# Will this change to a Trainium2 kernel pass its check?

The kernel runs 3 model parts in a row (qwen306, citri, f5) on the 8 cores of one Trainium2 chip. It is written with Tile and Bass and kept as a source tree under src/, which a build step joins into one file. The check builds it, runs it in the instruction-level simulator with the race detector on, and compares the outputs with a reference. The source before the change passes.

## The change

~~~diff
--- a/src/citri/config.py
+++ b/src/citri/config.py
@@ -7,6 +7,6 @@
 B_AT = (74, 72)
 POSITIONS = 640
 EPS = 1e-6
-WARM = {"halo": 7, "gelu": 8, "gate": (5, 6)}
+WARM = {"halo": 7, "gelu": 8, "pool": 8, "gate": (5, 6)}
 EDGE = 52
 
--- a/src/citri/gate.py
+++ b/src/citri/gate.py
@@ -1,55 +1,42 @@
 from concourse import mybir
 from src.citri.halo import blank_outside
-from src.common.mm import blocks, chain, cols
+from src.citri.mix import y_of
+from src.common.mm import chain, cols
 from src.common.order import Section
 from src.common.warm import warm
 from src.f5 import setup as f5
-from src.citri.config import COLS, CT, HT, POSITIONS, WARM
+from src.citri.config import COLS, CT, POSITIONS, WARM
 ALU, ACT, AX = mybir.AluOpType, mybir.ActivationFunctionType, mybir.AxisListType
-def down(k, s, b, half):
-    t, n = k.t, COLS[b]
+def biased(k, s, b, half):
+    n = COLS[b]
     for i in range(3 * half, 3 * half + 3):
-        w = [k.stream.use(s, f"cdown{b}{j}")[0].t for j in range(3)]
-        m = chain(s, cols(k.arena.bank(half), i % 3, n), [(cols(blocks(w[kk // 4], 4)[:, kk % 4, :], i), t["hid"][:, kk, 0:n]) for kk in range(HT)])
-    return s.pe(m)
-def biased(k, s, b, half, done):
-    n = COLS[b]
-    s.act.need(done)
-    for i in range(3 * half, 3 * half + 3):
-        y = cols(k.arena.bank(half), i % 3, n)
-        m = s.act(k.nc.scalar.activation(k.t["yb"][:, i, 0:n], y, ACT.Identity, bias=k.consts.col(f"b_down{b}", i)))
-    s.ends_at(m, k.arena.psum[0])
-    return blank_outside(k, s, m, 3 * half) if b == 0 else m
-def gate(k, b, fill, during=None, behind=None):
+        m = s.act(k.nc.scalar.activation(k.t["yb"][:, i, 0:n], y_of(k, b, i, n), ACT.Identity, bias=k.consts.col(f"b_down{b}", i)))
+    s.ends_at(m, k.arena.psum[0], k.arena.psum[1])
+    return m
+def gate(k, b, fill, during, behind=None):
     nc, t, c, ar = k.nc, k.t, k.consts, k.arena
     n = COLS[b]
     with Section(k, f"citri_gate{b}") as s:
+        y = [biased(k, s, b, half) for half in range(2)]
+        s.sp.need(y[0])
+        k.stream.pump(s, fill)
+        half = s.dve(nc.vector.tensor_scalar(out=t["lsh"][:, b, :], in0=c.span(f"ls{b}"), scalar1=0.5, scalar2=None, op0=ALU.mult))
         if b == 0:
-            f5.silu_cond(k, s)
-        y0 = down(k, s, b, 0)
-        if during:
-            during(s)
+            y = [blank_outside(k, s, y[i], 3 * i) for i in range(2)]
+        keep = during(s)
+        warm(k, s, WARM["pool"], 4)
         total = m = s.dve(nc.vector.tensor_reduce(out=t["pool"][:], in_=t["parts"][:].rearrange("p r f -> p f r"), axis=AX.X, op=ALU.add))
         s.dve.need(m)
         m = s.dve(nc.vector.scalar_tensor_tensor(out=t["pool16"][:], in0=t["pool"][:], scalar=1.0 / POSITIONS, in1=c.span(f"b_down{b}"), op0=ALU.mult, op1=ALU.add))
-        half = s.dve(nc.vector.tensor_scalar(out=t["lsh"][:, b, :], in0=c.span(f"ls{b}"), scalar1=0.5, scalar2=None, op0=ALU.mult))
         w, _ = k.stream.use(s, f"cse{b}")
         s.pe.need(m)
         z = ar.bank(7)[0:96, 0:1]
         s.dve.need(s.pe(chain(s, z, [(cols(w.t, i, 96), t["pool16"][:, i : i + 1]) for i in range(CT)])))
         m = s.dve(nc.vector.tensor_scalar(out=t["z16"][0:96, :], in0=z, scalar1=c.col(f"b_sq{b}")[0:96, :], scalar2=0.0, op0=ALU.add, op1=ALU.max))
-        y = [biased(k, s, b, 0, y0)]
-        y1 = down(k, s, b, 1)
         s.pe.need(m)
         for i in range(CT):
             m = nc.tensor.matmul(ar.bank(7)[:, 8 + i : 9 + i], w.t[0:96, 576 + 128 * i : 704 + 128 * i], t["z16"][0:96, :], start=True, stop=True)
         last = s.pe(m)
-        for j in range(3):
-            k.stream.free(s, f"cdown{b}{j}", y1)
-        s.ends_at(y1, t["hid"])
-        s.sp.need(total)
-        k.stream.pump(s, fill)
-        mod = f5.modulate(k, s, 5, None) if b == 0 else None
         warm(k, s, WARM["gate"][b], 4)
         s.dve.need(last)
         ex = m = s.dve(nc.vector.tensor_tensor(out=t["gate"][:], in0=ar.bank(7)[:, 8:14], in1=c.span(f"b_ex{b}"), op=ALU.add))
@@ -57,12 +44,9 @@
         m = s.act(nc.scalar.activation(t["gate"][:], t["gate"][:], ACT.Tanh, scale=0.5))
         s.dve.need(m, half)
         m = s.dve(nc.vector.scalar_tensor_tensor(out=t["gate"][:], in0=t["gate"][:], scalar=1.0, in1=t["lsh"][:, b, :], op0=ALU.add, op1=ALU.mult))
-        s.dve.need(m)
+        s.dve.need(m, *y)
         for fine in (False, True) if b == 0 else (False,):
             for i in range(CT):
-                if i == 3 and not fine:
-                    y.append(biased(k, s, b, 1, y1))
-                s.dve.need(y[i // 3])
                 x = t["xc0"][:, i, 2 : 2 + n] if b == 0 else t["x1"][:, i, 2 : 2 + n]
                 out = t["x1"][:, i, 0:n] if fine else t[f"xc1{i}"][:, 0:n] if b == 0 else t["y1T"][:, i, :]
                 x1 = s.dve(nc.vector.scalar_tensor_tensor(out=out, in0=t["yb"][:, i, 0:n], scalar=t["gate"][:, i : i + 1], in1=x, op0=ALU.mult, op1=ALU.add))
@@ -70,8 +54,8 @@
                     s.ends_at(x1, t[f"xc1{i}"])
                 if behind:
                     behind(s, i, x1)
-        if b == 0:
-            s.ends_at(f5.keep(k, s, 5, mod), ar.psum[2])
+        if keep:
+            keep()
         k.stream.free(s, f"cse{b}", last)
         s.ends_at(ex, ar.psum[3])
         s.ends_at(x1, *(t[x] for x in ("pool", "pool16", "lsh", "z16", "gate", "yb", "x1")), c.cols[1], c.cols[2])
--- a/src/citri/mix.py
+++ b/src/citri/mix.py
@@ -11,10 +11,13 @@
     for i in range(10 * part, 10 * part + 10):
         m = s.dve(k.nc.vector.tensor_scalar(out=k.t[f"dg{b}"][:, i, :], in0=k.consts.ident[:], scalar1=k.consts.col(f"taps{b}", i), scalar2=None, op0=ALU.mult))
     s.ends_at(m, k.t[f"dg{b}"], k.consts.cols[1], k.consts.ident)
-def mix(k, b, fill, x):
-    block(k, b, fill)
+def mix(k, b, x):
+    block(k, b)
     x.all_gather((k.t["parts"][:], k.t["part"][:], "R p f -> S p R f"))
-def block(k, b, fill):
+def y_of(k, b, i, n):
+    at = (COLS[b] + 1) * (i // 3)
+    return k.arena.bank(i % 3)[:, at : at + n]
+def block(k, b):
     nc, t, c, ar = k.nc, k.t, k.consts, k.arena
     n, dg = COLS[b], k.t[f"dg{b}"]
     xc = [t[f"xc1{i}"] for i in range(CT)] if b else [t["xc0"][:, i, :] for i in range(CT)]
@@ -26,8 +29,6 @@
             own = own_columns(k, s)
             warm(k, s, WARM["halo"], 4)
             s.pe.need(own)
-            s.sp.need(own)
-            k.stream.pump(s, fill)
         wide = lambda i: c.cols16[:, tap + i : tap + i + 1].to_broadcast([128, 128])
         m = chain(s, ar.bank(2)[:, 0:n], [(wide(j * CT + i), xc[i][:, j : j + n]) for i in range(CT) for j in range(TAPS)])
         s.act.need(s.pe(m))
@@ -74,12 +75,15 @@
         s.ends_at(spreaded, ar.psum[1])
         up.append(s.pe(project(2, range(1, 4))))
         warm(k, s, WARM["gelu"], 7)
-        gelu, sums = [], []
+        gelu, summed = [], []
+        own = [(at, t["sums"][:, e]) for e, at in enumerate((slice(A_AT[b], A_AT[b] + 64), slice(B_AT[b], B_AT[b] + 16)))]
         def total(g):
+            four = slice(4 * g, 4 * g + 4)
             s.dve.need(gelu[g])
-            for e, (at, w0) in enumerate(((A_AT[b], 64), (B_AT[b], 16))):
-                m = s.dve(nc.vector.tensor_reduce(out=t["sums"][:, e, 4 * g : 4 * g + 4], in_=t["hid"][:, 4 * g : 4 * g + 4, at : at + w0], axis=AX.X, op=ALU.add))
-            sums.append(m)
+            for at, sums in own:
+                m = s.dve(nc.vector.tensor_reduce(out=sums[:, four], in_=t["hid"][:, four, at], axis=AX.X, op=ALU.add))
+            s.dve.need(m)
+            summed.append(s.dve(nc.vector.tensor_tensor(out=t["hid"][:, four, n], in0=own[0][1][:, four], in1=own[1][1][:, four], op=ALU.add)))
         for g in range(3):
             if g:
                 biased.append(bias(g))
@@ -96,24 +100,32 @@
                 total(g - 1)
         s.ends_at(m, t["rstd"], t["bias"])
         total(2)
-        s.dve.need(*sums)
-        m = s.dve(nc.vector.tensor_tensor(out=t["sums16"][:], in0=t["sums"][:, 0, :], in1=t["sums"][:, 1, :], op=ALU.add))
         downs = [k.stream.use(s, f"cdown{b}{j}") for j in range(3)]
-        s.pe.need(m, *[x for _, x in downs])
-        for i in range(CT):
-            pairs = [(cols(blocks(downs[kk // 4][0].t, 4)[:, kk % 4, :], i), t["sums16"][:, kk : kk + 1]) for kk in range(HT)]
-            m = chain(s, ar.bank(7)[:, i : i + 1], pairs)
-        s.dve.need(s.pe(m))
-        pooled = s.dve(nc.vector.tensor_copy(t["part"][:], ar.bank(7)[:, 0:CT]))
+        def down(i, k0=0, k1=HT):
+            for kk in range(k0, k1, 4):
+                s.pe.need(summed[kk // 4], downs[kk // 4][1])
+            pairs = [(cols(blocks(downs[kk // 4][0].t, 4)[:, kk % 4, :], i), t["hid"][:, kk, 0 : n + 1]) for kk in range(k0, k1)]
+            return chain(s, y_of(k, b, i, n + 1), pairs, first=not k0, more=k1 < HT)
+        for k0 in range(0, HT, 4):
+            for i in range(3):
+                down(i, k0, k0 + 4)
+        for i in range(3, CT):
+            m = down(i)
+        done = s.pe(m)
+        s.dve.need(done)
+        for bank, banks in ((ar.psum[0], 2), (ar.psum[1], 1)):
+            got = bank[:, 0 : 512 * banks].rearrange("p (a n) -> p a n", n=512)[:, :, n :: n + 1][:, :, 0:2]
+            out = t["part"][:].rearrange("p (h a) -> p a h", h=2)[:, 0:2] if banks == 2 else t["part"][:].rearrange("p (h a) -> p a h", h=2)[:, 2:3]
+            pooled = s.dve(nc.vector.tensor_copy(out, got))
         for j in range(3):
             k.stream.free(s, f"cup{b}{j}", up[j])
-            s.ends_at(pooled, downs[j][0].t)
+            k.stream.free(s, f"cdown{b}{j}", done)
         s.ends_at(conv, *(xc if b else [t["xc0"]]), dg, c.cols16)
         s.ends_at(sq[1], t["cen"])
         s.ends_at(cen[1], t["mean"])
         s.ends_at(up[2], t["h"], t["sq"])
-        s.ends_at(pooled, t["part"], t["sums"], t["sums16"], ar.psum[3])
-        s.ends_at(pooled, t["hid"])
+        s.ends_at(done, t["hid"])
+        s.ends_at(pooled, t["part"], t["sums"], *ar.psum)
         s.ends_at(h[1], c.cols[1])
         s.ends_at(biased[2], c.cols[2])
 
--- a/src/citri/plan.py
+++ b/src/citri/plan.py
@@ -15,11 +15,10 @@
     "mean": (15680, [P, 92], F32),
     "rstd": (10048, [P, 92], F32),
     "h": (70080, [P, 6, 94], BF16),
-    "hid": (71264, [P, 12, 92], BF16),
+    "hid": (71264, [P, 12, 94], BF16),
     "yb": (16384, [P, 6, 92], F32),
     "x1": (18592, [P, 6, 92], F32),
     "sums": (20800, [P, 3, 12], F32),
-    "sums16": (20960, [P, 12], BF16),
     "part": (20992, [P, 6], F32),
     "parts": (21024, [P, 8, 6], F32),
     "pool": (21216, [P, 6], F32),
--- a/src/f5/setup.py
+++ b/src/f5/setup.py
@@ -33,6 +33,7 @@
     s.dve.need(m)
     m = s.dve(nc.vector.tensor_scalar(out=f["sc16"][:], in0=f["th"][:], scalar1=0.5, scalar2=None, op0=ALU.mult))
     s.ends_at(m, f["th"], f["sc16"], k.consts.cols[2])
+    return m
 def modulate(k, s, bank, ready):
     f = k.f
     s.pe.need(ready)
@@ -45,11 +46,13 @@
         k.stream.free(s, f"fmod{j}", last)
     s.ends_at(last, f["sc16"])
     return last
-def keep(k, s, bank, done):
-    s.dve.need(done)
-    m = s.dve(k.nc.vector.tensor_tensor(out=k.f["modS"][:], in0=k.arena.bank(bank)[:, 0:6], in1=k.consts.span("f5_b_mod"), op=ALU.add))
-    s.ends_at(m, k.f["modS"], k.consts.cols[2])
-    return m
+def condition(k, s):
+    done = modulate(k, s, 5, silu_cond(k, s))
+    def keep():
+        s.dve.need(done)
+        m = s.dve(k.nc.vector.tensor_tensor(out=k.f["modS"][:], in0=k.arena.bank(5)[:, 0:6], in1=k.consts.span("f5_b_mod"), op=ALU.add))
+        s.ends_at(m, k.f["modS"], k.consts.cols[2], k.arena.psum[2])
+    return keep
 def derived(k, s):
     nc, f, c = k.nc, k.f, k.consts
     for j, (scale, gate, bias) in enumerate(((SCALE_A, GATE_A, "f5_b_o"), (SCALE_M, GATE_M, "f5_b_down"))):
--- a/src/qwen306/mlp.py
+++ b/src/qwen306/mlp.py
@@ -91,7 +91,7 @@
         last = down(k, s, q["hidP"], prod, groups, keep)
         s.ends_at(last, q["hidP"], *(k.stream.items[f"down{j}"].t for j in range(GROUPS)))
     x.to_partner(*((q[f"partR{i}"][:], q[f"partS{i}"][:]) for i in range(2)))
-def finish(k):
+def finish(k, fill):
     nc, q, ar = k.nc, k.q, k.arena
     groups = (6, 0, 4), (7, 4, 6), (3, 6, 8)
     with Section(k, "qwen_down") as s:
@@ -108,6 +108,8 @@
             y.append(s.dve(nc.vector.tensor_tensor(out=flat(q["y0T"][:, c0:c1, :]), in0=acc, in1=flat(q["x2T"][:, c0:c1, :]), op=ALU.add)))
             s.ends_at(y[-1], ar.psum[bank // 2])
         last = down(k, s, q["hidO"], [None] * GROUPS, groups, output)
+        s.sp.need(y[-1])
+        k.stream.pump(s, fill)
         for j in range(GROUPS):
             k.stream.free(s, f"down{j}", last)
         for kk in range(KT):
--- a/src/schedule.py
+++ b/src/schedule.py
@@ -48,20 +48,20 @@
     qmlp.own_pass(k)
     with exchange(k, q["partR0"][:], q["partR1"][:], k.t["eA"][:], sems=3) as x:
         qmlp.partner_pass(k, x)
-        qmlp.finish(k)
+        qmlp.finish(k, "fwo0")
         halo.gather(k, x, 2)
 def citri(k):
     t, f = k.t, k.f
     with exchange(k, t["parts"][:]) as x:
-        mix(k, 0, "fqkv", x)
-    gate(k, 0, "fup1")
+        mix(k, 0, x)
+    gate(k, 0, "fup2", lambda s: setup.condition(k, s))
     mod = (f["mod"][:].rearrange("p (r f) -> p r f", r=8), f["modS"][:], "R p f -> S p R f")
     entry = [(f[f"hA{i}"][:].rearrange("p r k t -> p r (k t)"), f[f"hS{i}"][:].rearrange("p k t -> p (k t)"), "R p f -> S p R f") for i in range(2)]
     entry.append((f["rsA"][:], f["rsS"][:], "R p f -> S p R f"))
     with exchange(k, t["parts"][:], *(out for out, _, _ in (mod, *entry)), sems=5) as x:
         x.all_gather(mod, sem=1)
-        mix(k, 1, None, x)
-        gate(k, 1, "fup3", lambda s: setup.prepare(k, s), lambda s, i, ready: setup.mean(k, s, i, ready))
+        mix(k, 1, x)
+        gate(k, 1, "fdown0", lambda s: setup.prepare(k, s), lambda s, i, ready: setup.mean(k, s, i, ready))
         f5_attention.centre(k)
         x.gather_each(*entry[:2], sem=2)
         f5_attention.norm(k)
~~~

## Review

Which files make up src/, and where are the citri and f5 parts that the change touches?

~~~text
$ wc -l src/*
    1 src/NAME
  206 src/build.py
   11 src/citri/config.py
   79 src/citri/gate.py
   43 src/citri/halo.py
  118 src/citri/mix.py
   22 src/citri/output.py
   51 src/citri/plan.py
   29 src/common/arena.py
   95 src/common/attend.py
   67 src/common/consts.py
   47 src/common/exchange.py
   20 src/common/kit.py
   17 src/common/mm.py
   36 src/common/norm.py
   45 src/common/order.py
   19 src/common/softmax.py
   48 src/common/stream.py
    6 src/common/warm.py
   92 src/f5/attention.py
   11 src/f5/config.py
   77 src/f5/mlp.py
   33 src/f5/norm.py
    7 src/f5/output.py
   59 src/f5/plan.py
   91 src/f5/setup.py
   12 src/main.py
   61 src/qwen306/attention.py
   10 src/qwen306/config.py
  123 src/qwen306/mlp.py
   61 src/qwen306/oproj.py
    7 src/qwen306/output.py
   57 src/qwen306/plan.py
  138 src/qwen306/qkv.py
   34 src/qwen306/start.py
   84 src/schedule.py
 1917 total
~~~

The listing shows 36 files, with src/citri/mix.py at 118 lines and src/common/mm.py at 17. What is the order of instructions, waits and tile ends in the mixing section before the change, up to line 80?

~~~text
$ cat -n src/citri/mix.py | sed -n '1,80p'
1	from concourse import mybir
2	from src.common.mm import blocks, chain, cols
3	from src.common.norm import rstd_diagonal, spread
4	from src.common.order import Section
5	from src.common.warm import warm
6	from src.citri.config import A_AT, B_AT, C, COLS, CT, EPS, HT, TAPS, WARM
7	from src.citri.halo import own_columns
8	ALU, ACT, AX = mybir.AluOpType, mybir.ActivationFunctionType, mybir.AxisListType
9	BACK = 1024.0 / C
10	def diagonals(k, s, b, part):
11	    for i in range(10 * part, 10 * part + 10):
12	        m = s.dve(k.nc.vector.tensor_scalar(out=k.t[f"dg{b}"][:, i, :], in0=k.consts.ident[:], scalar1=k.consts.col(f"taps{b}", i), scalar2=None, op0=ALU.mult))
13	    s.ends_at(m, k.t[f"dg{b}"], k.consts.cols[1], k.consts.ident)
14	def mix(k, b, fill, x):
15	    block(k, b, fill)
16	    x.all_gather((k.t["parts"][:], k.t["part"][:], "R p f -> S p R f"))
17	def block(k, b, fill):
18	    nc, t, c, ar = k.nc, k.t, k.consts, k.arena
19	    n, dg = COLS[b], k.t[f"dg{b}"]
20	    xc = [t[f"xc1{i}"] for i in range(CT)] if b else [t["xc0"][:, i, :] for i in range(CT)]
21	    part = lambda name: t[name][:, :, 0:n]
22	    part3 = lambda bank: bank[:, 0 : 3 * n].rearrange("p (k n) -> p k n", k=3)
23	    tap = c.where[f"taps{b}"][1]
24	    with Section(k, f"citri_mix{b}") as s:
25	        if b == 0:
26	            own = own_columns(k, s)
27	            warm(k, s, WARM["halo"], 4)
28	            s.pe.need(own)
29	            s.sp.need(own)
30	            k.stream.pump(s, fill)
31	        wide = lambda i: c.cols16[:, tap + i : tap + i + 1].to_broadcast([128, 128])
32	        m = chain(s, ar.bank(2)[:, 0:n], [(wide(j * CT + i), xc[i][:, j : j + n]) for i in range(CT) for j in range(TAPS)])
33	        s.act.need(s.pe(m))
34	        m = s.act(nc.scalar.activation(t["mean"][:, 0:n], ar.bank(2)[:, 0:n], ACT.Copy, scale=-1.0 / C))
35	        s.dve.need(m)
36	        s.dve(nc.vector.tensor_copy(t["h"][:, :, n : n + 1], c.span(f"b_a{b}").unsqueeze(2)))
37	        cen, sq, h = [], [], []
38	        gain = c.span(f"g_a{b}").unsqueeze(2).to_broadcast([128, CT, n])
39	        for g in range(2):
40	            u, three = part3(ar.bank(g)), slice(3 * g, 3 * g + 3)
41	            for i in range(3 * g, 3 * g + 3):
42	                m = chain(s, u[:, i - 3 * g, :], [(dg[:, j * CT + i, :], xc[i][:, j : j + n]) for j in range(TAPS)])
43	            conv = s.pe(m)
44	            s.dve.need(conv)
45	            cen.append(s.dve(nc.vector.tensor_tensor(out=part("cen")[:, three, :], in0=u, in1=t["mean"][:, 0:n].unsqueeze(1).to_broadcast([128, 3, n]), op=ALU.add)))
46	            s.act.need(cen[g])
47	            sq.append(s.act(nc.scalar.activation(part("sq")[:, three, :], part("cen")[:, three, :], ACT.Square)))
48	            s.dve.need(cen[g])
49	            h.append(s.dve(nc.vector.tensor_tensor(out=part("h")[:, three, :], in0=part("cen")[:, three, :], in1=gain[:, three, :], op=ALU.mult)))
50	        s.ends_at(cen[1], ar.psum[0])
51	        up = []
52	        items = [k.stream.use(s, f"cup{b}{g}") for g in range(3)]
53	        def project(g, tiles, k0=0, k1=CT):
54	            s.pe.need(items[g][1])
55	            for i in tiles:
56	                pairs = [(cols(blocks(items[g][0].t, CT)[:, kk, :], i), t["h"][:, kk, 0 : n + 1]) for kk in range(k0, k1)]
57	                m = chain(s, cols(ar.bank(4 + g), i, n + 1), pairs, [h[kk // 3] for kk in range(k0, k1)], first=not k0, more=k1 < CT)
58	            return m
59	        for k0 in (0, 3):
60	            for g in range(3):
61	                project(g, (0,), k0, k0 + 3)
62	        rest = rstd_diagonal(k, s, [t["sq"][:, i, :] for i in range(CT)], [sq[i // 3] for i in range(CT)], n, BACK, EPS, 3, t["rs"], t["diag"])
63	        next(rest)
64	        for g in range(2):
65	            up.append(s.pe(project(g, range(1, 4))))
66	        def bias(g):
67	            s.dve.need(up[g])
68	            added = ar.bank(4 + g)[:, 0 : 4 * n + 4].rearrange("p (k n) -> p k n", k=4)[:, :, n]
69	            return s.dve(nc.vector.tensor_tensor(out=t["bias"][:, 4 * g : 4 * g + 4], in0=added, in1=c.span(f"b_up{b}")[:, 4 * g : 4 * g + 4], op=ALU.add))
70	        biased = [bias(0)]
71	        rstd, m = spread(k, s, t["diag"], n, 3, next(rest))
72	        s.dve.need(m)
73	        spreaded = s.dve(nc.vector.tensor_copy(t["rstd"][:, 0:n], rstd))
74	        s.ends_at(spreaded, ar.psum[1])
75	        up.append(s.pe(project(2, range(1, 4))))
76	        warm(k, s, WARM["gelu"], 7)
77	        gelu, sums = [], []
78	        def total(g):
79	            s.dve.need(gelu[g])
80	            for e, (at, w0) in enumerate(((A_AT[b], 64), (B_AT[b], 16))):
~~~

What do the last lines of src/citri/mix.py order, wait for and release before the change?

~~~text
$ cat -n src/citri/mix.py | sed -n '80,118p'
80	            for e, (at, w0) in enumerate(((A_AT[b], 64), (B_AT[b], 16))):
81	                m = s.dve(nc.vector.tensor_reduce(out=t["sums"][:, e, 4 * g : 4 * g + 4], in_=t["hid"][:, 4 * g : 4 * g + 4, at : at + w0], axis=AX.X, op=ALU.add))
82	            sums.append(m)
83	        for g in range(3):
84	            if g:
85	                biased.append(bias(g))
86	            pre, four = t[f"pre{g % 2}"][:, :, 0:n], lambda ap: ap.unsqueeze(1).to_broadcast([128, 4, n])
87	            s.dve.need(up[g], spreaded, gelu[g - 2] if g > 1 else None)
88	            m = s.dve(nc.vector.tensor_tensor(out=pre, in0=ar.bank(4 + g)[:, 0 : 4 * n + 4].rearrange("p (k n) -> p k n", k=4)[:, :, 0:n], in1=four(t["rstd"][:, 0:n]), op=ALU.mult))
89	            s.ends_at(m, ar.psum[(4 + g) // 2])
90	            s.dve.need(m, biased[g])
91	            m = s.dve(nc.vector.tensor_tensor(out=pre, in0=pre, in1=t["bias"][:, 4 * g : 4 * g + 4].unsqueeze(2).to_broadcast([128, 4, n]), op=ALU.add))
92	            s.act.need(m)
93	            gelu.append(s.act(nc.scalar.activation(t["hid"][:, 4 * g : 4 * g + 4, 0:n], pre, ACT.Gelu_apprx_tanh)))
94	            s.ends_at(gelu[g], t[f"pre{g % 2}"])
95	            if g:
96	                total(g - 1)
97	        s.ends_at(m, t["rstd"], t["bias"])
98	        total(2)
99	        s.dve.need(*sums)
100	        m = s.dve(nc.vector.tensor_tensor(out=t["sums16"][:], in0=t["sums"][:, 0, :], in1=t["sums"][:, 1, :], op=ALU.add))
101	        downs = [k.stream.use(s, f"cdown{b}{j}") for j in range(3)]
102	        s.pe.need(m, *[x for _, x in downs])
103	        for i in range(CT):
104	            pairs = [(cols(blocks(downs[kk // 4][0].t, 4)[:, kk % 4, :], i), t["sums16"][:, kk : kk + 1]) for kk in range(HT)]
105	            m = chain(s, ar.bank(7)[:, i : i + 1], pairs)
106	        s.dve.need(s.pe(m))
107	        pooled = s.dve(nc.vector.tensor_copy(t["part"][:], ar.bank(7)[:, 0:CT]))
108	        for j in range(3):
109	            k.stream.free(s, f"cup{b}{j}", up[j])
110	            s.ends_at(pooled, downs[j][0].t)
111	        s.ends_at(conv, *(xc if b else [t["xc0"]]), dg, c.cols16)
112	        s.ends_at(sq[1], t["cen"])
113	        s.ends_at(cen[1], t["mean"])
114	        s.ends_at(up[2], t["h"], t["sq"])
115	        s.ends_at(pooled, t["part"], t["sums"], t["sums16"], ar.psum[3])
116	        s.ends_at(pooled, t["hid"])
117	        s.ends_at(h[1], c.cols[1])
118	        s.ends_at(biased[2], c.cols[2])
~~~

Before the change the sums go through bank 7 and the down projection waits until the gate. Possible hazards named by the change: hid growing 48 bytes per partition in src/citri/plan.py, banks 0 to 2 held through the exchange, stream slots, and the column n of hid. What lies beside hid?

~~~text
$ cat -n src/citri/plan.py | sed -n '1,51p'
1	from src.citri.config import EDGE
2	from src.common.arena import BF16, F32, P, WORK
3	TABLE = {
4	    "dg0": (53760, [P, 30, 128], BF16),
5	    "dg1": (61440, [P, 30, 128], BF16),
6	    "xc0": (4096, [P, 6, 96], BF16),
7	    **{f"xc1{i}": (5248 + 192 * i, [P, 96], BF16) for i in range(6)},
8	    "eS": (6400, [P, 2, EDGE], BF16),
9	    "eA": (49152, [P, 12, 2, EDGE], BF16),
10	    "pre0": (8576, [P, 4, 92], F32),
11	    "cen": (10784, [P, 6, 92], F32),
12	    "sq": (35328, [P, 6, 128], BF16),
13	    "pre1": (14112, [P, 4, 92], F32),
14	    "bias": (15616, [P, 12], F32),
15	    "mean": (15680, [P, 92], F32),
16	    "rstd": (10048, [P, 92], F32),
17	    "h": (70080, [P, 6, 94], BF16),
18	    "hid": (71264, [P, 12, 92], BF16),
19	    "yb": (16384, [P, 6, 92], F32),
20	    "x1": (18592, [P, 6, 92], F32),
21	    "sums": (20800, [P, 3, 12], F32),
22	    "sums16": (20960, [P, 12], BF16),
23	    "part": (20992, [P, 6], F32),
24	    "parts": (21024, [P, 8, 6], F32),
25	    "pool": (21216, [P, 6], F32),
26	    "pool16": (21248, [P, 6], BF16),
27	    "z16": (21280, [P, 1], BF16),
28	    "gate": (21312, [P, 6], F32),
29	    "lsh": (21344, [P, 2, 6], F32),
30	    "rs": (21408, [P, 1], F32),
31	    "diag": (21440, [P, 92], F32),
32	    "y1T": (21824, [P, 6, 88], BF16),
33	}
34	IN_RING = {"y1all": (54528, [P, 8, 768], BF16)}
35	ELSEWHERE = {"cup12": WORK + 36864, "cdown10": WORK + 43008}
36	def loads(ins):
37	    def cut(k):
38	        return lambda t: t[:, 0:3072].rearrange("p (k n) -> p k n", k=k)
39	    def rows(w):
40	        return w.rearrange("(k p) n -> p k n", p=P)
41	    out = []
42	    for b in (0, 1):
43	        for j in range(3):
44	            out.append((f"cup{b}{j}", 3072, [(cut(6), rows(ins[f"citri_w_up{b}"][:, 512 * j : 512 * (j + 1)]))]))
45	        for j in range(3):
46	            out.append((f"cdown{b}{j}", 3072, [(cut(4), rows(ins[f"citri_w_down{b}"][512 * j : 512 * (j + 1), :]))]))
47	        out.append((f"cse{b}", 1344, [
48	            (lambda t: t[:, 0:576].rearrange("p (k n) -> p k n", k=6), rows(ins[f"citri_w_sq{b}"])),
49	            (lambda t: t[0:96, 576:1344], ins[f"citri_w_ex{b}"][:, :]),
50	        ]))
51	    return out
~~~

How does the arena hold banks, and what do its tiles cover?

~~~text
$ cat -n src/common/arena.py | sed -n '1,29p'
1	from concourse import mybir
2	BF16, F32 = mybir.dt.bfloat16, mybir.dt.float32
3	P = 128
4	RING = 126 * 1024
5	KEEP = RING
6	WORK = KEEP + 8192
7	TOTAL = 207 * 1024
8	class Arena:
9	    def __init__(self, nc, stack):
10	        self.nc = nc
11	        self.base = (nc.sbuf_base + 31) // 32 * 32
12	        stack.enter_context(nc.sbuf_tensor("arena", [P, TOTAL], mybir.dt.uint8))
13	        self.placed = {}
14	        self.warm = self.at("warm", [P, 512], BF16, KEEP + 4480)
15	        self.psum = [nc.alloc_psum_tensor(f"pair{i}", [P, 1024], F32) for i in range(4)]
16	    def at(self, name, shape, dtype, offset):
17	        size = 4 if dtype == F32 else 2
18	        for n in shape[1:]:
19	            size *= n
20	        assert offset + size <= TOTAL, (name, offset, size)
21	        t = self.nc.alloc_sbuf_tensor_at(name, list(shape), dtype, offset=self.base + offset)
22	        self.placed[name] = t
23	        return t
24	    def plan(self, table, prefix, base=WORK):
25	        return {n: self.at(f"{prefix}_{n}", shape, dtype, base + off) for n, (off, shape, dtype) in table.items()}
26	    def bank(self, i):
27	        return self.psum[i // 2][:, (i % 2) * 512 : (i % 2 + 1) * 512]
28	    def bank16(self, i):
29	        return self.bank(i).bitcast(BF16)
~~~

The waits printed in the mix section are written through its Section object s. What do need and ends_at place, and what happens at the end of a section?

~~~text
$ cat -n src/common/order.py | sed -n '1,45p'
1	from typing import NamedTuple
2	class Mark(NamedTuple):
3	    lane: object
4	    n: int
5	class Lane:
6	    def __init__(self, engine, sem):
7	        self.engine, self.sem, self.n, self.seen = engine, sem, 0, {}
8	    def __call__(self, inst):
9	        inst.then_inc(self.sem, 1)
10	        self.n += 1
11	        return Mark(self, self.n)
12	    def need(self, *marks):
13	        for m in marks:
14	            if m is not None and self.seen.get(m.lane, 0) < m.n:
15	                self.engine.wait_ge(m.lane.sem, m.n)
16	                self.seen[m.lane] = m.n
17	class Section:
18	    def __init__(self, kit, name):
19	        self.kit, self.name, nc = kit, name, kit.nc
20	        self.pe = Lane(nc.tensor, kit.sems["pe"])
21	        self.act = Lane(nc.scalar, kit.sems["act"])
22	        self.dve = Lane(nc.vector, kit.sems["dve"])
23	        self.pool = Lane(nc.gpsimd, kit.sems["pool"])
24	        self.sp = Lane(nc.sync, kit.sems["sp"])
25	        self.dmas, self.ends, self.done = {}, {}, {}
26	    def __enter__(self):
27	        self.guard = self.kit.tc.tile_critical(name=self.name, done=self.done)
28	        self.guard.__enter__()
29	        return self
30	    def dma(self, sem, out, in_, engine=None):
31	        lane = self.dmas.setdefault(id(sem), Lane(None, sem))
32	        (engine or self.kit.nc.sync).dma_start(out=out, in_=in_).then_inc(sem, 16)
33	        lane.n += 16
34	        return Mark(lane, lane.n)
35	    def ends_at(self, mark, *tensors):
36	        for t in tensors:
37	            self.ends[id(t)] = (t, mark)
38	    def __exit__(self, *exc):
39	        if exc[0] is None:
40	            for t, mark in self.ends.values():
41	                self.done.setdefault((mark.lane.sem, mark.n), []).append(t[:])
42	            for lane in (self.pe, self.act, self.dve, self.pool, self.sp, *self.dmas.values()):
43	                if lane.n:
44	                    self.done.setdefault((lane.sem, lane.n), [])
45	        return self.guard.__exit__(*exc)
~~~

The change moves pumps and frees of streamed weights. How do use, free and pump in the stream behave, and in which order are slots filled?

~~~text
$ cat -n src/common/stream.py | sed -n '1,48p'
1	from src.common.arena import BF16, P, RING
2	from src.common.order import Section
3	SEMS = 12
4	class Item:
5	    def __init__(self, name, cols, parts):
6	        self.name, self.cols, self.parts = name, cols, parts
7	        self.at = self.t = self.sem = self.mark = self.section = self.freed = None
8	class Stream:
9	    def __init__(self, kit):
10	        self.kit = kit
11	        self.sems = [kit.tc.alloc_semaphore(f"ring{i}") for i in range(SEMS)]
12	        self.items, self.order, self.issued, self.head = {}, [], 0, 0
13	    def plan(self, loads, elsewhere={}):
14	        for name, cols, parts in loads:
15	            self.items[name] = item = Item(name, cols, parts)
16	            item.at, item.sem = elsewhere.get(name), self.sems[len(self.order) % SEMS]
17	            if item.at is None:
18	                item.at = self.head if self.head + 2 * cols <= RING else 0
19	                self.head = item.at + (2 * cols + 31) // 32 * 32
20	            item.t = self.kit.arena.at(f"w_{name}", [P, cols], BF16, item.at)
21	            self.order.append(item)
22	    def overwritten(self, item):
23	        end = item.at + 2 * item.cols
24	        return [o for o in self.order[: self.order.index(item)] if o.at < end and item.at < o.at + 2 * o.cols]
25	    def fill(self, last):
26	        with Section(self.kit, f"stream_{last}") as s:
27	            self.pump(s, last)
28	    def pump(self, s, last, engine=None):
29	        while self.issued < len(self.order):
30	            item = self.order[self.issued]
31	            self.issued += 1
32	            for before in self.overwritten(item):
33	                assert before.freed, f"{item.name} would overwrite {before.name}, still in use"
34	                if before.freed[0] is s:
35	                    s.sp.need(before.freed[1])
36	            for view, src in item.parts:
37	                item.mark = s.dma(item.sem, view(item.t), src, engine)
38	            item.section = s
39	            s.ends_at(item.mark, item.t)
40	            if item.name == last:
41	                return item
42	    def use(self, s, name):
43	        item = self.items[name]
44	        assert item.section is not None, f"{name} is not loaded yet"
45	        return item, (item.mark if item.section is s else None)
46	    def free(self, s, name, mark):
47	        self.items[name].freed = (s, mark)
48	        s.ends_at(mark, self.items[name].t)
~~~

The change calls silu_cond and modulate from a new function condition. What do the setup functions of f5 wait for, write and end?

~~~text
$ cat -n src/f5/setup.py | sed -n '1,80p'
1	from concourse import mybir
2	from src.common.mm import blocks, chain, cols, turn_blocks
3	from src.f5.config import GATE_A, GATE_M, KT, SCALE, SCALE_A, SCALE_M, SHIFT_A
4	ALU, ACT = mybir.AluOpType, mybir.ActivationFunctionType
5	def load(k, s):
6	    for j, n in enumerate(("f5_cos", "f5_sin")):
7	        m = s.dma(k.loads[2], k.f["cnat"][:, j], k.ins[n].rearrange("(i p) f -> p i f", p=128))
8	    s.ends_at(m, k.f["cnat"])
9	def tables(k, s):
10	    nc, f, ar = k.nc, k.f, k.arena
11	    a = s.pool(nc.gpsimd.memset(f["turn"][:], 0.0))
12	    b = s.pool(nc.gpsimd.memset(f["spread"][:], 0.0))
13	    s.pool.need(a, b)
14	    for odd, fill in ((1, 1.0), (0, -1.0)):
15	        half = f["turn"][:].rearrange("p (i e) -> p i e", e=2)[:, :, odd]
16	        turn = s.pool(nc.gpsimd.affine_select(out=half, in_=half, pattern=[[-2, 64]], compare_op=ALU.not_equal, fill=fill, base=odd - 1, channel_multiplier=1))
17	    wide = f["spread"][:].rearrange("p (h i e) -> p h i e", h=2, e=2)
18	    spread = s.pool(nc.gpsimd.affine_select(out=wide, in_=wide, pattern=[[0, 2], [-1, 32], [0, 2]], compare_op=ALU.not_equal, fill=1.0, base=0, channel_multiplier=1))
19	    s.dve.need(s.pe(turn_blocks(s, ar.bank16(7), [f["cnat"][:, j, i, :] for j in range(2) for i in range(4)])))
20	    m = s.dve(nc.vector.tensor_copy(f["c32"][:].rearrange("p j n -> p (j n)"), ar.bank16(7)[0:32, :]))
21	    for j, n in enumerate(("cosT", "sinT")):
22	        yield
23	        s.pe.need(m, spread)
24	        s.dve.need(s.pe(nc.tensor.matmul(ar.bank(7), f["spread"][:], f["c32"][:, j, :], start=True, stop=True)))
25	        m = s.dve(nc.vector.tensor_copy(f[n][:], ar.bank(7)))
26	    s.ends_at(turn, f["turn"])
27	    s.ends_at(m, f["spread"], f["cnat"], f["c32"], f["cosT"], f["sinT"], ar.psum[3])
28	def silu_cond(k, s):
29	    nc, f, cond = k.nc, k.f, k.consts.span("f5_cond")
30	    m = s.act(nc.scalar.activation(f["th"][:], cond, ACT.Tanh, scale=0.5))
31	    s.dve.need(m)
32	    m = s.dve(nc.vector.scalar_tensor_tensor(out=f["th"][:], in0=f["th"][:], scalar=1.0, in1=cond, op0=ALU.add, op1=ALU.mult))
33	    s.dve.need(m)
34	    m = s.dve(nc.vector.tensor_scalar(out=f["sc16"][:], in0=f["th"][:], scalar1=0.5, scalar2=None, op0=ALU.mult))
35	    s.ends_at(m, f["th"], f["sc16"], k.consts.cols[2])
36	def modulate(k, s, bank, ready):
37	    f = k.f
38	    s.pe.need(ready)
39	    w = [k.stream.use(s, f"fmod{j}") for j in range(2)]
40	    s.pe.need(*[loaded for _, loaded in w])
41	    for i in range(6):
42	        m = chain(s, k.arena.bank(bank)[:, i : i + 1], [(cols(blocks(w[kk // 4][0].t, 4)[:, kk % 4, :], i), f["sc16"][:, kk : kk + 1]) for kk in range(KT)])
43	    last = s.pe(m)
44	    for j in range(2):
45	        k.stream.free(s, f"fmod{j}", last)
46	    s.ends_at(last, f["sc16"])
47	    return last
48	def keep(k, s, bank, done):
49	    s.dve.need(done)
50	    m = s.dve(k.nc.vector.tensor_tensor(out=k.f["modS"][:], in0=k.arena.bank(bank)[:, 0:6], in1=k.consts.span("f5_b_mod"), op=ALU.add))
51	    s.ends_at(m, k.f["modS"], k.consts.cols[2])
52	    return m
53	def derived(k, s):
54	    nc, f, c = k.nc, k.f, k.consts
55	    for j, (scale, gate, bias) in enumerate(((SCALE_A, GATE_A, "f5_b_o"), (SCALE_M, GATE_M, "f5_b_down"))):
56	        nc.vector.tensor_scalar(out=f["mod1"][:, 8 * j : 8 * j + 8], in0=f["mod"][:, 8 * scale : 8 * scale + 8], scalar1=1.0, scalar2=None, op0=ALU.add)
57	        m = s.dve(nc.vector.tensor_tensor(out=f["mb"][:, 8 * j : 8 * j + 8], in0=f["mod"][:, 8 * gate : 8 * gate + 8], in1=c.span(bias), op=ALU.mult))
58	    s.ends_at(m, f["mod"], f["mod1"], f["mb"], c.cols[2])
59	    return m
60	def prepare(k, s):
61	    nc, f, c = k.nc, k.f, k.consts
62	    item, loaded = k.stream.use(s, "fqkv")
63	    w, acc = blocks(item.t, KT), k.arena.bank(3)
64	    sh = s.dve(nc.vector.tensor_copy(f["sh16"][:], f["mod"][:, 8 * SHIFT_A : 8 * SHIFT_A + 8]))
65	    s.pe.need(loaded, sh)
66	    for j in range(3):
67	        m = chain(s, acc[:, j : j + 1], [(cols(w[:, kk, :], j), f["sh16"][:, kk : kk + 1]) for kk in range(KT)])
68	    shifted = s.pe(m)
69	    s.dve.need(derived(k, s), shifted)
70	    for j, (n, scale) in enumerate((("q", 1.0), ("k", SCALE), ("v", 1.0))):
71	        m = s.dve(nc.vector.tensor_scalar(out=f["bias"][:, j : j + 1], in0=acc[:, j : j + 1], scalar1=c.col(f"f5_b_{n}"), scalar2=scale, op0=ALU.add, op1=ALU.mult))
72	    s.ends_at(m, f["bias"], k.arena.psum[1], c.cols[2])
73	    s.ends_at(shifted, f["sh16"], item.t)
74	def scale_weights(k, s):
75	    nc, f, m = k.nc, k.f, None
76	    item = k.stream.use(s, "fqkv")[0]
77	    w, gain = blocks(item.t, KT), lambda i: f["mod1"][:, i : i + 1]
78	    for i in range(6):
79	        if i < 2:
80	            s.dve.need(m)
~~~

The stream asserts that an overwritten item was freed, and ends_at keeps one mark per tile: prepare in src/f5/setup.py line 72 ends psum[1] on DVE after ACT reads bank 2. Which sizes and places do the f5 tiles and loads have?

~~~text
$ cat -n src/f5/plan.py | sed -n '1,59p'
1	from src.common.arena import BF16, F32, P
2	from src.f5.config import PARTS, WIDE
3	KEPT = {
4	    "turn": (5504, [P, P], BF16),
5	    "cosT": (6144, [P, 512], BF16),
6	    "sinT": (7168, [P, 512], BF16),
7	}
8	TABLE = {
9	    "cnat": (74240, [P, 2, 4, 32], BF16),
10	    "c32": (66048, [32, 2, 512], BF16),
11	    "spread": (68096, [32, P], BF16),
12	    "th": (58880, [P, 8], F32),
13	    "sc16": (58912, [P, 8], BF16),
14	    "modS": (58944, [P, 6], F32),
15	    "mod": (58976, [P, 48], F32),
16	    "mod1": (59168, [P, 16], F32),
17	    "mb": (59232, [P, 16], F32),
18	    "bias": (59296, [P, 3], F32),
19	    "rs": (59328, [P, 1], F32),
20	    "sh16": (59360, [P, 8], BF16),
21	    "wt": (59392, [P, 384], F32),
22	    "xb": (0, [P, 8, 64], F32),
23	    "cen": (2048, [P, 8, 64], F32),
24	    "nrm": (4096, [P, 8, 64], F32),
25	    "sq": (6144, [P, 8, 64], BF16),
26	    **{f"hS{i}": (7168 + 384 * i, [P, 3, 64], BF16) for i in range(2)},
27	    "rsS": (7936, [P, 64], F32),
28	    "rsA": (2048, [P, 8, 64], F32),
29	    **{f"hA{i}": (22880 + 3072 * i, [P, 8, 3, 64], BF16) for i in range(2)},
30	    "qn": (36864, [P, 3, 512], F32),
31	    "qb": (16384, [P, 3, 512], BF16),
32	    "t1": (59392, [P, 2, 512], BF16),
33	    "t2": (61440, [P, 2, 512], BF16),
34	    "qkT": (63488, [P, 2, 512], BF16),
35	    "V": (65536, [P, 4, 128], BF16),
36	    "dg": (70912, [P, 64], F32),
37	    **{f"prob{i}": (20480 + 2048 * i, [P, 2, 512], BF16) for i in range(2)},
38	    "probT": (24576, [P, 2, 1024], BF16),
39	    "stat": (28672, [P, 32], F32),
40	    "mS": (28800, [P, 8, 64], BF16),
41	    "mA": (29824, [P, 8, 64], BF16),
42	    "x2": (30848, [P, 8, 64], F32),
43	    "h2": (66816, [P, 8, 64], BF16),
44	    "hid": (67840, [P, 16, 64], BF16),
45	    "y2T": (69888, [P, 8, 64], BF16),
46	    "x16": (71168, [P, 8, 64], BF16),
47	    **{f"y2all{i}": (36864 + 4096 * i, [64, 8, WIDE], BF16) for i in range(PARTS)},
48	}
49	def loads(ins):
50	    def cut(k, a=0, b=None):
51	        return lambda t: t[:].rearrange("p (k n) -> p k n", k=k)[:, :, a:b]
52	    def rows(w):
53	        return w.rearrange("(k p) n -> p k n", p=P)
54	    out = [(f"fmod{j}", 3072, [(cut(4), rows(ins["f5_w_mod"][512 * j : 512 * (j + 1), :]))]) for j in range(2)]
55	    out.append(("fqkv", 3072, [(cut(8, 128 * j, 128 * (j + 1)), rows(ins[f"f5_w_{n}"])) for j, n in enumerate("qkv")]))
56	    out += [(f"fwo{j}", 4096, [(cut(4), rows(ins["f5_w_o"][512 * j : 512 * (j + 1), :]))]) for j in range(2)]
57	    out += [(f"fup{j}", 4096, [(cut(8), rows(ins["f5_w_up"][:, 512 * j : 512 * (j + 1)]))]) for j in range(4)]
58	    out += [(f"fdown{j}", 4096, [(cut(4), rows(ins["f5_w_down"][512 * j : 512 * (j + 1), :]))]) for j in range(4)]
59	    return out
~~~

The overwrite question for hid and for the ring needs the qwen side as well. Which tiles and which loads, with what column counts, does the qwen plan place?

~~~text
$ cat -n src/qwen306/plan.py | sed -n '1,57p'
1	from src.common.arena import BF16, F32, P
2	from src.qwen306.config import GROUPS
3	QKV = (("q", 0, 256), ("k", 256, 128), ("v", 384, 128))
4	TABLE = {
5	    **{f"xin{i}": (2048 * i, [P, 1024], BF16) for i in range(8)},
6	    "xT": (66048, [P, 4, 8, 128], BF16),
7	    "ropeA": (20480, [P, 8, 2, 128], BF16),
8	    "ropeB": (24576, [P, 8, 2, 128], BF16),
9	    "cos": (32768, [P, 8, 64], BF16),
10	    "sin": (33792, [P, 8, 64], BF16),
11	    "gain": (35840, [P, 256], BF16),
12	    "ga16": (36352, [P, 8], BF16),
13	    "ga": (36384, [P, 8], F32),
14	    "qk": (36864, [P, 2, 384], BF16),
15	    "t1": (38400, [P, 2, 384], BF16),
16	    "t2": (39936, [P, 2, 384], BF16),
17	    "rop": (41472, [P, 2, 384], BF16),
18	    "junkx0": (43008, [P, 1024], BF16),
19	    "junkx1": (16384, [P, 1024], BF16),
20	    "junk": (28672, [P, 2, 384], BF16),
21	    "stat": (45056, [P, 128], F32),
22	    "qkT": (45568, [P, 3, 1024], BF16),
23	    "V": (51712, [P, 8, 128], BF16),
24	    **{f"prob{i}": (4096 * i, [P, 2, 1024], BF16) for i in range(2)},
25	    "probT": (8192, [P, 2, 2048], BF16),
26	    **{f"mix{side}{half}": (at, [P, 8, 2, 64], BF16)
27	       for side, half, at in (("S", "A", 53760), ("S", "B", 55808), ("R", "A", 57856), ("R", "B", 59904))},
28	    "xo": (61952, [P, 1024], BF16),
29	    "xoT": (64000, [P, 8, 128], BF16),
30	    "x2T": (0, [P, 8, 128], F32),
31	    "sqT": (16384, [P, 8, 128], BF16),
32	    "h2T": (18432, [P, 8, 128], BF16),
33	    "hidO": (20480, [P, 12, 128], BF16),
34	    "hidP": (23552, [P, 12, 128], BF16),
35	    "h2P": (8576, [P, 8, 128], BF16),
36	    "h2S": (14720, [P, 8, 128], BF16),
37	    **{f"part{side}{i}": (at + 3072 * i, [P, (6, 2)[i], 128], F32) for side, at in (("S", 10624), ("R", 70144)) for i in range(2)},
38	    "sil": (26624, [P, 2, 512], F32),
39	    "rb": (30720, [P, 128], F32),
40	    "y0T": (31232, [P, 8, 128], BF16),
41	    "y0n": (33280, [P, 1024], BF16),
42	}
43	IN_RING = {"y0all": (33024, [P, 8, 1024], BF16)}
44	def loads(ins):
45	    def cut(k):
46	        return lambda t: t[:].rearrange("p (k n) -> p k n", k=k)
47	    def rows(w):
48	        return w.rearrange("(k p) n -> p k n", p=P)
49	    out = [(f"w{w}", 8 * n, [(cut(8), ins[f"qwen306_w_{w}"].rearrange("(p k) n -> p k n", k=8))]) for w, _, n in QKV]
50	    for j in range(4):
51	        out.append((f"wo{j}", 4096, [(cut(4), rows(ins["qwen306_w_o"][512 * j : 512 * (j + 1), :]))]))
52	    for j in range(GROUPS):
53	        for w in ("gate", "up"):
54	            out.append((f"{w}{j}", 4096, [(cut(8), rows(ins[f"qwen306_w_{w}"][:, 512 * j : 512 * (j + 1)]))]))
55	    for j in range(GROUPS):
56	        out.append((f"down{j}", 4096, [(cut(4), rows(ins["qwen306_w_down"][512 * j : 512 * (j + 1), :]))]))
57	    return out
~~~

Ring items fmod0 to fwo0 lie at 54528 to 81152, below down0 at 90112, so the moved pump is clear of the down items. For tiles 0 to 2 the down projection now accumulates over three partial chains; tiles 3 to 5 take one chain each. What do chain, cols and blocks do with first and more, and with the list of marks?

~~~text
$ grep -rnE . src/common/mm.py
1:def chain(s, acc, pairs, ready=None, first=True, more=False):
2:    for i, (lhs, rhs) in enumerate(pairs):
3:        if ready:
4:            s.pe.need(ready[i])
5:        m = s.kit.nc.tensor.matmul(acc, lhs, rhs, start=first and i == 0, stop=not more and i == len(pairs) - 1)
6:    return m
7:def blocks(t, k):
8:    return t[:].rearrange("p (k n) -> p k n", k=k)
9:def cols(ap, i, n=128):
10:    return ap[:, n * i : n * i + n]
11:def turn_blocks(s, bank, sources):
12:    at = 0
13:    for x in sources:
14:        rows, width = x.shape[1], x.shape[0]
15:        m = s.kit.nc.tensor.transpose(bank[0:rows, at : at + width], x, s.kit.consts.ident[0:width, 0:width])
16:        at += width
17:    return m
~~~

In gate 1, the DVE mark of prepare replaces the ACT mark of biased for psum[1], and y of tiles 2 and 5 now lies in bank 2. Does mean in src/f5/setup.py wait for the x1 mark before every matmul, including the repeated ones?

~~~text
$ cat -n src/f5/setup.py | sed -n '74,91p'
74	def scale_weights(k, s):
75	    nc, f, m = k.nc, k.f, None
76	    item = k.stream.use(s, "fqkv")[0]
77	    w, gain = blocks(item.t, KT), lambda i: f["mod1"][:, i : i + 1]
78	    for i in range(6):
79	        if i < 2:
80	            s.dve.need(m)
81	            m = s.dve(nc.vector.tensor_scalar(out=f["wt"][:], in0=w[:, i + 6, :], scalar1=gain(i + 6), scalar2=None, op0=ALU.mult))
82	            s.dve.need(m)
83	            m = s.dve(nc.vector.scalar_tensor_tensor(out=w[:, i, :], in0=w[:, i, :], scalar=gain(i), in1=f["wt"][:], op0=ALU.mult, op1=ALU.add))
84	        else:
85	            m = s.dve(nc.vector.tensor_scalar(out=w[:, i, :], in0=w[:, i, :], scalar1=gain(i), scalar2=None, op0=ALU.mult))
86	    s.ends_at(m, item.t, f["wt"], f["mod1"])
87	def mean(k, s, i, ready):
88	    s.pe.need(ready)
89	    for again in range(1 + (i < 2)):
90	        m = k.nc.tensor.matmul(k.arena.bank(2)[:, 0:64], k.consts.ones[:], k.t["y1T"][:, i, 0:64], start=i + again == 0, stop=i == 5)
91	    s.ends_at(s.pe(m), k.arena.psum[1], k.consts.ones)
~~~

Mean waits for x1. Whether the one DVE copy may span banks 0 and 1 stays without a rule read. Does the changed kernel pass the check?

## Verdict

1. The change moves the down projection into the mix section, with the sums as column n of hid, and keeps y in banks 0 to 2 until the gate.
2. Memory: hid ends at 71264 + 12*94*2 = 73520, before cnat at 74240. It overlaps partR1 (from 70144 + 3072 = 73216), as before.
3. Column n: DVE waits for gelu[g] and for the partial sums; PE waits for summed[g]. Reads of n+1 columns find written data.
4. PSUM: cen and the rstd copy precede summed on DVE; the ACT read of mean is waited for at mix.py line 35. Each bank closes its first group before the second starts. Columns n and 2n+1 match y_of. Copying across banks 0 and 1 is likely allowed; no rule was read.
5. Gate 1: prepare uses bank 3. mean writes bank 2 only after x1, which waits for both y marks; its PE mark is the last for psum[1].
6. Ring: fmod0 to fwo0 take 54528 to 81152, below down0 at 90112. fup2 overwrites down1 and down2, freed in finish; fdown0 overwrites cup02 and cdown00, freed in mix 0.
7. condition waits for silu_cond before PE; keep waits for modulate.
8. The heaviest risk, y overwritten in bank 2, is closed.

Forecast: passes.

## The check

~~~text
tile_stack_qwen306_citri_f5.py: 34 modules, 1746 lines
Relative error of output 0 in the simulator: 3.079e-03
Relative error of output 1 in the simulator: 3.588e-03
Relative error of output 2 in the simulator: 4.451e-03
1 passed
~~~

## What the pass rests on

The check passed with errors of at most 4.451e-03, so this check accepted the DVE copy over two banks. The wait on summed in mix.py orders the bytes of hid that the down chains on PE read. Where does the simulator raise the race and the uninitialized-read errors?

~~~text
$ grep -rnE 'potentially conflicting with|RaceCondition|ninitialized' lib/concourse/bass_interp.py
(library or docs, not printed)
~~~

Where do summed and done stand in the changed mix.py?

~~~text
$ grep -rnE 'summed|done|s\.pe\.need' src/citri/mix.py
31:            s.pe.need(own)
55:            s.pe.need(items[g][1])
78:        gelu, summed = [], []
86:            summed.append(s.dve(nc.vector.tensor_tensor(out=t["hid"][:, four, n], in0=own[0][1][:, four], in1=own[1][1][:, four], op=ALU.add)))
106:                s.pe.need(summed[kk // 4], downs[kk // 4][1])
114:        done = s.pe(m)
115:        s.dve.need(done)
122:            k.stream.free(s, f"cdown{b}{j}", done)
127:        s.ends_at(done, t["hid"])
~~~

The lines gave the wait on summed at line 106 of src/citri/mix.py, and lib/concourse/bass_interp.py names RaceCondition without the site of the uninitialized check. With that wait gone, does the check stop at a race on hid, or at another check first?

The safety rests on line 106 of src/citri/mix.py, where PE waits for summed[kk // 4] before each chain over hid. That DVE mark follows the wait for gelu[g], so it guards both the activations that ACT writes in columns 0 to n-1 and the sums that DVE writes in column n. Without it PE still keeps its own order, but likely starts the down projection right behind the warm matmuls, while ACT and DVE are still writing hid. Nothing inside the section then orders these accesses.

~~~diff
--- a/src/citri/mix.py
+++ b/src/citri/mix.py
@@ -103,7 +103,7 @@
         downs = [k.stream.use(s, f"cdown{b}{j}") for j in range(3)]
         def down(i, k0=0, k1=HT):
             for kk in range(k0, k1, 4):
-                s.pe.need(summed[kk // 4], downs[kk // 4][1])
+                s.pe.need(downs[kk // 4][1])
             pairs = [(cols(blocks(downs[kk // 4][0].t, 4)[:, kk % 4, :], i), t["hid"][:, kk, 0 : n + 1]) for kk in range(k0, k1)]
             return chain(s, y_of(k, b, i, n + 1), pairs, first=not k0, more=k1 < HT)
         for k0 in range(0, HT, 4):
~~~

Data race: the race detector likely raises a RaceCondition on hid in citri_mix0, between a PE matmul read and the ACT gelu write or the DVE write of the sums in column n.

~~~text
tile_stack_qwen306_citri_f5.py: 34 modules, 1746 lines
E   concourse.bass_interp.WorkerRaceCondition: Worker process crashed during simulation: 1 (exit code 1), 2 (exit code 1), 3 (exit code 1), 4 (exit code 1), 5 (exit code 1), 6 (exit code 1), 7 (exit code 1), 8 (exit code 1)
E   Worker 1 raised bass_rust.RaceCondition: Single-core race (core 0)
E   READ(timed_kernel/c_hid_181) without proper synchronization with prior op WRITE(timed_kernel/c_hid_181) which is Activation instruction #130, but this READ is only synchronized with Activation instructions through #129.
E   Prior Instruction I-4358 : ACT Activation wait:S[DMAHOSTGEN0_88]>=32 out=[dt.bfloat16@timed_kernel/c_hid_181_set:[[1128, 128], [94, 4], [1, 92]]] in=[dt.float32@timed_kernel/c_pre0_173_set:[[368, 128], [1, 368]], 0, 1, 0] func=ActivationFunctionType.Gelu_apprx_tanh  update:S[lane_act]++1 layer=timed_kernel
E   Current Instruction I-4387 :  PE Matmult wait:S[collective_4_88]>=16 out=[dt.float32@pair0_set:[[1024, 128], [1, 93]]] in=[dt.bfloat16@timed_kernel/c_hid_181_set:[[1128, 128], [1, 93]], dt.bfloat16@timed_kernel/w_cdown00_263_set:[[3072, 128], [1, 128]]] start_tensor_calc=True stop_tensor_calc=False tile_size=(128, 128) tile_position=(0, 0)  layer=timed_kernel
E   Prior WRITE AP: PhysicalAccessPattern(ap=[[1128, 128], [94, 4], [1, 92]], offset=0, dtype=dt.bfloat16, dynamic_ap_info=None, memref='timed_kernel/c_hid_181', memsetref='timed_kernel/c_hid_181_set', shape_register=None, bass_ap=None)
E   Current READ AP: PhysicalAccessPattern(ap=[[1128, 128], [1, 93]], offset=0, dtype=dt.bfloat16, dynamic_ap_info=None, memref='timed_kernel/c_hid_181', memsetref='timed_kernel/c_hid_181_set', shape_register=None, bass_ap=None)
E   Shadow view of prior WRITE:1620
E   Shadow view of current READ:1624
E   Prior Instruction Traceback:
E     File "test_sim_stack_qwen306_citri_f5.py", line 1161, in test_tile_stack_qwen306_citri_f5
E       _rtest()
E     File "test_sim_stack_qwen306_citri_f5.py", line 867, in test_tile_stack_qwen306_citri_f5
E       _ret = tile_stack_qwen306_citri_f5_kernel(tc, ins, outs)
E     File "src/main.py:12, in tile_stack_qwen306_citri_f5_kernel
E       schedule__run(common_kit__Kit(tc, ins, outs, stack))
E     File "src/schedule.py:32, in schedule__run
E       schedule__citri(k)
E     File "src/schedule.py:56, in schedule__citri
E       citri_mix__mix(k, 0, x)
E     File "src/citri/mix.py:15, in citri_mix__mix
E       citri_mix__block(k, b)
E     File "src/citri/mix.py:97, in citri_mix__block
E       gelu.append(s.act(nc.scalar.activation(t["hid"][:, 4 * g : 4 * g + 4, 0:n], pre, citri_mix__ACT.Gelu_apprx_tanh)))
E   Current Instruction Traceback:
E     File "test_sim_stack_qwen306_citri_f5.py", line 1161, in test_tile_stack_qwen306_citri_f5
E       _rtest()
E     File "test_sim_stack_qwen306_citri_f5.py", line 867, in test_tile_stack_qwen306_citri_f5
E       _ret = tile_stack_qwen306_citri_f5_kernel(tc, ins, outs)
E     File "src/main.py:12, in tile_stack_qwen306_citri_f5_kernel
E       schedule__run(common_kit__Kit(tc, ins, outs, stack))
E     File "src/schedule.py:32, in schedule__run
E       schedule__citri(k)
E     File "src/schedule.py:56, in schedule__citri
E       citri_mix__mix(k, 0, x)
E     File "src/citri/mix.py:15, in citri_mix__mix
E       citri_mix__block(k, b)
E     File "src/citri/mix.py:111, in citri_mix__block
E       down(i, k0, k0 + 4)
E     File "src/citri/mix.py:108, in down
...
E     File "src/common/mm.py:5, in common_mm__chain
E       m = s.kit.nc.tensor.matmul(acc, lhs, rhs, start=first and i == 0, stop=not more and i == len(pairs) - 1)
E   caused by RuntimeError: in instruction I-4387: OpDebugInfo(OpDebugInfoData { op_name: None, tensorizer_id: None, filename: Some("tile_stack_qwen306_citri_f5.py"), lineno: Some(278), bass_funcname: Some("common_mm__chain"), kernel_name: Some("test_tile_stack_qwen306_citri_f5:timed_kernel"), 
E   (The other workers' errors are in this exception's `raised`, and on stderr.)
1 failed
~~~

## Why

In the changed src/citri/mix.py the down chains on PE read hid, whose columns 0 to n-1 ACT writes and whose column n DVE writes. DVE waits for gelu[g] before it forms the sums of group g, and PE waits for summed[kk // 4], so one DVE mark covers both writers of that group. The changed kernel passed; with only that wait removed, worker 1 raised a RaceCondition between the PE read of hid and the ACT gelu write. That run does not isolate column n, and no run tests the ring, the PSUM banks or the copy over two banks separately.

In the mix section, before the change and in the version that passed, each down chain on PE followed a DVE mark set after the gelu writes its data came from; without that wait the changed kernel raced.

Read before the verdict: src/citri/mix.py:1-80, src/citri/mix.py:80-118, src/citri/plan.py:1-51, src/common/arena.py:1-29, src/common/order.py:1-45, src/common/stream.py:1-48, src/f5/setup.py:1-80, src/f5/plan.py:1-59, src/qwen306/plan.py:1-57, src/f5/setup.py:74-91.
